# Will this change to a Trainium2 kernel pass its check?

The kernel runs 3 model parts in a row (vith, minicpm2, bitnet) on the 8 cores of one Trainium2 chip. It is written with Tile and Bass and kept as a source tree under src/, which a build step joins into one file. The check builds it, runs it in the instruction-level simulator with the race detector on, and compares the outputs with a reference. The source before the change passes.

## The change

~~~diff
--- a/src/bitnet/plan.py
+++ b/src/bitnet/plan.py
@@ -16,14 +16,14 @@
     Load("b_wu", "bitnet_w_up", "(p k) n -> p k n"),
 ]
 def plan(a):
-    a.buf("b_kn", (P, PAIRS // 4, 4, c.HD), BF16, "v_qkv", "m_ffnB")
-    a.buf("b_kT", (P, PAIRS, PAST), BF16, "m_qkvB", "b_attn")
+    a.buf("b_kn", (P, PAIRS // 4, 4, c.HD), BF16, "v_ffnA", "m_ffnB")
+    a.buf("b_kT", (P, PAIRS, PAST), BF16, "m_ffnA2", "b_attn")
     a.buf("b_vn", (PAST, PAIRS, c.HD), BF16, "m_qkvB", "b_attn")
     a.buf("b_wqkv", (P, c.TILES, Q_OWN + 2 * KV_OWN), BF16, "m_qkvA", "b_qkv")
     a.buf("b_wo", (P, c.TILES, Q_OWN), BF16, "m_ffnA", "b_out")
     a.buf("b_wg", (P, c.TILES, FF_OWN), BF16, "m_ffnB2", "b_ffn")
     a.buf("b_wu", (P, c.TILES, FF_OWN), BF16, "b_attn", "b_ffn")
-    a.buf("b_wd", (c.FF_P, CORES, c.FF_TILES, Q_OWN), BF16, "b_attn", "end")
+    a.buf("b_wd", (c.FF_P, CORES, c.FF_TILES, Q_OWN), BF16, "b_out", "end")
     a.buf("b_rope", (P, P), BF16, "start", "b_attn")
     a.buf("b_gm", (c.T, Q_OWN), BF16, "start", "b_out")
     a.buf("b_rms", (P, c.T), F32, "b_out", "b_ffn")
--- a/src/minicpm2/plan.py
+++ b/src/minicpm2/plan.py
@@ -21,8 +21,8 @@
     a.buf("m_cs", (P, 2, 2, c.T), BF16, "start", "m_qkvB")
     a.buf("m_perm", (P, P), BF16, "start", "m_qkvB")
     a.buf("m_sign", (P, 3), F32, "start", "v_attn")
-    a.buf("m_wqkv", (P, c.TILES, Q + 2 * K), BF16, "v_qkv", "m_qkvB")
-    a.buf("m_wo", (MIX_P, MIX_TILES, c.D), BF16, "v_qkv", "m_ffnA2")
+    a.buf("m_wqkv", (P, c.TILES, Q + 2 * K), BF16, "v_out", "m_qkvB")
+    a.buf("m_wo", (MIX_P, MIX_TILES, c.D), BF16, "v_out", "m_ffnA2")
     for i in range(2):
         a.buf(f"m_mixT{i}", (MIX_P, MIX_TILES, P), BF16, "m_qkvA", "m_ffnA2")
     a.buf("m_sum", (P, CORES, c.TILES, GROUPS[0].mine), BF16, "m_qkvA", "m_ffnA2")
@@ -35,7 +35,7 @@
     a.buf("m_part", (P, CORES, c.TILES, GROUPS[0].mine), BF16, "m_ffnA", "b_out")
     for g in GROUPS:
         n, (arrive, attn, out, ffn, leave) = g.mine, PHASES[g.name]
-        a.buf(f"m_x{g.name}", (P, c.TILES, n), BF16, arrive, "b_out")
+        a.buf(f"m_x{g.name}", (P, c.TILES, n), BF16, arrive, "m_ffnB")
         a.buf(f"m_h{g.name}", (P, c.TILES, n), BF16, arrive, attn)
         a.buf(f"m_mix{g.name}", (P, g.chunks, c.COLS), BF16, attn, out)
         a.buf(f"m_x1{g.name}", (P, c.TILES, n), F32, out, leave)
--- a/src/schedule.py
+++ b/src/schedule.py
@@ -76,79 +76,79 @@
     small = chain(*(call(v_norm_in.turn_own_rows, k, g) for g in (A, B)), m_rope.make(k), call(b_rope.make, k))
     run(weave(v_qkv.run(k, B), *spread(small, 2)))
 WINDOWS = [
-    900, *[430] * 7,
-    *[350] * 3, *[300] * 4,
-    *[400] * 3, *[280] * 4, *[350] * 5,
-    800, *[500] * 3, 900, 900, *[500] * 4, 0,
+    650, 650, *[480] * 6, *[450] * 3,
+    *[350] * 3, *[400] * 5,
+    *[450] * 3, *[240] * 8, *[300] * 6,
+    1400, 500, 500, 900, 900, *[550] * 4, 0,
 ]
 def load_later(k, stream):
     issue = lambda loads: lambda: stream.issue(loads)
-    hidden, values, down = (lambda f=f: f(k, stream) for f in (m_plan.load_hidden, b_cache.load_values, b_plan.load_down))
-    first, b = (hidden, issue(m_plan.DOWN_LOADS)), b_plan.LOADS
+    keys, hidden, values, down = (
+        lambda f=f: f(k, stream) for f in (b_cache.load_keys, m_plan.load_hidden, b_cache.load_values, b_plan.load_down)
+    )
+    first, b = (issue(m_plan.LOADS), issue(m_plan.OUT_LOADS), hidden, keys, issue(m_plan.DOWN_LOADS)), b_plan.LOADS
     stream.later(WINDOWS, *first, issue(b[:3]), values, issue(b[3:4]), issue(b[4:5]), issue(b[5:]), down)
 def warm(k, n):
     for _ in range(n):
         keep_warm(k, 1)
         yield
 def vith_middle(k, stream):
-    b_cache.load_keys(k, stream)
-    stream.issue(m_plan.LOADS + m_plan.OUT_LOADS)
     load_later(k, stream)
     run(weave(v_attention.run(k), *spread(warm(k, 4), 1, times=4)))
-    stream.window()
     run(v_ffn.fold_bias(k))
-    run(v_out_proj.project(k, A))
+    run(weave(v_out_proj.project(k, A), *spread(stream.windows(2), 1, times=2)))
     run(weave(v_out_proj.normalize(k, A), *spread(v_out_proj.project(k, B), 1)))
-    run(weave(v_out_proj.normalize(k, B), *spread(warm(k, 8), 1, times=3, count=3)))
+    run(weave(v_out_proj.normalize(k, B), *spread(warm(k, 6), 1, times=3, count=2)))
 def vith_to_minicpm2(k, stream):
     scale = m_qkv.scale_weights(k)
-    run(weave(v_ffn.run(k, A), *spread(stream.windows(7), 2, times=7), *spread(scale, 1, times=6, count=2)))
+    run(weave(v_ffn.run(k, A), *spread(stream.windows(6), 3, times=6), *spread(scale, 1, times=6, count=2)))
     first = chain(call(v_handover.finish, k, A), m_norm_in.run(k, A))
-    run(weave(v_ffn.run(k, B), (5, first, 2), (6, first, 1), (7, first, 0)))
+    script = [*spread(stream.windows(3), 3, times=3), (5, first, 2), (6, first, 1), (7, first, 0)]
+    run(weave(v_ffn.run(k, B), *script))
     run(weave(m_qkv.heads(k, A), *spread(stream.windows(3), 3, times=3)))
     v_handover.finish(k, B)
     second = m_norm_in.run(k, B)
     run(limit(second, 1))
     first = m_out_proj.project(k, A, 0)
-    script = [(1, second, 1), (2, second, 0), *spread(stream.windows(4), 4, times=4), *spread(first, 5, times=4)]
+    script = [(1, second, 1), (2, second, 0), *spread(stream.windows(5), 4, times=5), *spread(first, 5, times=4)]
     run(weave(m_attention.run(k, A), *spread(warm(k, 3), 2, times=3), *script))
 def minicpm2(k, stream):
     run(m_out_proj.project(k, A, 1))
-    run(weave(m_qkv.heads(k, B), *spread(stream.windows(3), 4, times=3)))
-    k.keys = b_cache.turn_keys(k)
-    run(limit(k.keys, 5))
+    run(weave(m_qkv.heads(k, B), *spread(stream.windows(3), 3, times=3)))
     norms, ffn = m_out_proj.normalize(k, A), m_ffn.run(k, A)
     m_out_proj.finish(k, A)
     run(limit(norms, 1))
-    script = [(1, norms, 1), (2, norms, 0), *spread(ffn, 3, times=6), *spread(stream.windows(4), 5, times=4)]
+    script = [(1, norms, 1), (2, norms, 0), *spread(ffn, 4, times=5), *spread(stream.windows(8), 1, times=8)]
     run(weave(m_attention.run(k, B), *script))
-    loads, scale = stream.windows(5), b_qkv.scale_weights(k)
-    run(weave(ffn, *spread(loads, 1, times=5), *spread(scale, 1, times=7, count=3)))
+    loads, scale = stream.windows(6), b_qkv.scale_weights(k)
+    run(weave(ffn, *spread(loads, 1, times=6), *spread(scale, 1, times=7, count=3)))
     m_ffn.send(k, A)
+    k.keys = b_cache.turn_keys(k)
     run(*(m_out_proj.project(k, B, t) for t in B.range), limit(k.keys, 6))
 def minicpm2_to_bitnet(k, stream):
-    run(b_norm_in.run(k))
+    rows = chain(*(v_handover.turn_rows(k, g) for g in (A, B)))
+    run(weave(b_norm_in.run(k), *spread(rows, 1, times=2, count=2)))
     run(m_handover.turn_rows(k, A))
     b_norm_in.send_rows(k)
+    run(k.keys)
     m_out_proj.finish(k, B)
-    run(weave(m_out_proj.normalize(k, B), *spread(k.keys, 1, times=2, count=2)), stream.windows(1))
+    run(m_out_proj.normalize(k, B))
     b_norm_in.in_order(k)
+    run(stream.windows(1))
     b_qkv.run(k)
     b_qkv.send(k)
+    v_handover.send_rows(k)
+    m_handover.send_rows(k, A)
     ffn = m_ffn.run(k, B)
-    run(weave(limit(ffn, 4), *spread(stream.windows(3), 2, times=3)))
-    rows = chain(*(v_handover.turn_rows(k, g) for g in (A, B)))
+    run(weave(limit(ffn, 3), *spread(stream.windows(2), 2, times=2)))
     b_attention.turn_heads(k)
-    gpsimd_behind(k, k.buf("b_cols")[:, 0, :])
-    m_handover.send_rows(k, A)
     run(weave(b_attention.attend(k), *spread(stream.windows(2), 1, times=2)))
     b_attention.send(k)
+    v_handover.store(k)
     m_handover.store(k, A)
-    run(weave(limit(ffn, 3), *spread(stream.windows(4), 1, times=4)), rows)
-    v_handover.send_rows(k)
+    run(weave(limit(ffn, 4), *spread(stream.windows(4), 1, times=4)))
     b_out_proj.project(k)
     b_out_proj.send(k)
-    v_handover.store(k)
     run(ffn)
     m_ffn.send(k, B)
 def bitnet(k, stream):
--- a/src/vith/plan.py
+++ b/src/vith/plan.py
@@ -50,7 +50,7 @@
         a.buf(f"v_x1{g.name}", (P, c.TILES, n), F32, "v_out", after)
         a.buf(f"v_h2{g.name}", (P, c.TILES, n), BF16, "v_out", ffn)
         down.plan(a, c, g, ffn, ffn)
-        a.buf(f"v_rows{g.name}", (n, c.D), BF16, "b_out", "b_ffn")
+        a.buf(f"v_rows{g.name}", (n, c.D), BF16, "m_ffnB", "b_attn")
 def w_up(k):
     return k.buf("v_hidden")[:, 0, :].rearrange("p (k n) -> p k n", k=c.TILES)
 def w_down(k):
~~~

## Review

The diff moves the first and last phase of several tiles through a.buf in the three plan.py files. This look asks where the buf declarations and the code that receives them stand in src, and which phase names each declaration carries.

~~~text
$ grep -rnE 'a\.buf\(|def buf|PHASES|ORDER =' src
src/main.py:13:    arena = Arena(schedule.PHASES)
src/main.py:14:    consts.plan(arena, schedule.PHASES[0], schedule.PHASES[-1])
src/main.py:15:    vectors.plan(arena, schedule.PHASES[0], schedule.PHASES[-1])
src/main.py:17:    exchange.plan(arena, schedule.PHASES[0], schedule.PHASES[-1])
src/minicpm2/plan.py:18:PHASES = {"A": ("v_ffnB", "m_qkvA", "m_qkvB", "m_ffnA", "m_ffnB"), "B": ("m_qkvA", "m_qkvB", "m_ffnA2", "b_attn", "b_out")}
src/minicpm2/plan.py:20:    a.buf("m_cs_rows", (P, 2, CHUNKS, TURNED), BF16, "start", "v_attn")
src/minicpm2/plan.py:21:    a.buf("m_cs", (P, 2, 2, c.T), BF16, "start", "m_qkvB")
src/minicpm2/plan.py:22:    a.buf("m_perm", (P, P), BF16, "start", "m_qkvB")
src/minicpm2/plan.py:23:    a.buf("m_sign", (P, 3), F32, "start", "v_attn")
src/minicpm2/plan.py:24:    a.buf("m_wqkv", (P, c.TILES, Q + 2 * K), BF16, "v_qkv", "m_qkvB")
src/minicpm2/plan.py:25:    a.buf("m_wo", (MIX_P, MIX_TILES, c.D), BF16, "v_qkv", "m_ffnA2")
src/minicpm2/plan.py:27:        a.buf(f"m_mixT{i}", (MIX_P, MIX_TILES, P), BF16, "m_qkvA", "m_ffnA2")
src/minicpm2/plan.py:28:    a.buf("m_sum", (P, CORES, c.TILES, GROUPS[0].mine), BF16, "m_qkvA", "m_ffnA2")
src/minicpm2/plan.py:29:    a.buf("m_wgu", (P, 2, c.TILES, c.FF_TILES * c.FF_P), BF16, "v_out", "b_attn")
src/minicpm2/plan.py:30:    a.buf("m_wdown", (c.FF_P, c.FF_TILES, c.D), BF16, "v_ffnA", "b_out")
src/minicpm2/plan.py:31:    a.buf("m_qA", (P, c.T), BF16, "m_qkvA", "m_qkvB")
src/minicpm2/plan.py:32:    a.buf("m_qB", (c.HD, c.T), BF16, "m_qkvA", "m_qkvB")
src/minicpm2/plan.py:33:    a.buf("m_kk", (P, c.T), BF16, "m_qkvA", "m_qkvB")
src/minicpm2/plan.py:34:    a.buf("m_v", (P, CHUNKS, c.HD), BF16, "m_qkvA", "m_qkvB")
src/minicpm2/plan.py:35:    a.buf("m_part", (P, CORES, c.TILES, GROUPS[0].mine), BF16, "m_ffnA", "b_out")
src/minicpm2/plan.py:37:        n, (arrive, attn, out, ffn, leave) = g.mine, PHASES[g.name]
src/minicpm2/plan.py:38:        a.buf(f"m_x{g.name}", (P, c.TILES, n), BF16, arrive, "b_out")
src/minicpm2/plan.py:39:        a.buf(f"m_h{g.name}", (P, c.TILES, n), BF16, arrive, attn)
src/minicpm2/plan.py:40:        a.buf(f"m_mix{g.name}", (P, g.chunks, c.COLS), BF16, attn, out)
src/minicpm2/plan.py:41:        a.buf(f"m_x1{g.name}", (P, c.TILES, n), F32, out, leave)
src/minicpm2/plan.py:42:        a.buf(f"m_h2{g.name}", (P, c.TILES, n), BF16, out, ffn)
src/minicpm2/plan.py:44:        a.buf(f"m_y{g.name}", (P, c.TILES, n), BF16, leave, "b_ffn")
src/minicpm2/plan.py:45:        a.buf(f"m_rows{g.name}", (n, c.D + (1024 if g is GROUPS[0] else 0)), BF16, leave, "b_ffn")
src/schedule.py:34:PHASES = [
src/common/down.py:4:    arena.buf(f"{cfg.name}_hid{g.name}", (cfg.FF_P, cfg.FF_TILES - 1, g.tokens), BF16, first, last)
src/common/down.py:5:    arena.buf(f"{cfg.name}_last{g.name}", (cfg.FF_P, g.tokens), BF16, first, last)
src/common/arena.py:40:    def buf(self, name, shape, dtype, first, last, over=""):
src/common/consts.py:5:    arena.buf("ident", (P, P), BF16, first, last)
src/common/consts.py:6:    arena.buf("ident32", (P, P), F32, first, last)
src/common/consts.py:7:    arena.buf("ones", (P, P), BF16, first, last)
src/common/consts.py:8:    arena.buf("ones32", (P, P), F32, first, last)
src/common/consts.py:9:    arena.buf("power", (P, P), F32, first, last)
src/common/consts.py:10:    arena.buf("warm", (P, 512), BF16, first, last)
src/common/consts.py:11:    arena.buf("causal", (P, P), BF16, first, last)
src/common/vectors.py:12:    arena.buf("vec_rows", (P, P), BF16, first, first)
(93 lines in all)
~~~

The buf declarations are listed, with the receiver at src/common/arena.py:40 and PHASES at src/schedule.py:34; the list was cut at 40 of 93 lines. This look follows arena.py: does placement check the ranges of phases, and what separates two tiles that share bytes?

~~~text
$ grep -rnE '.*' src/common/arena.py
1:import random
2:from dataclasses import dataclass
3:from src.common.dims import P, size
4:LIMIT = 184 * 1024
5:GRAIN = 64
6:ORDERS = 600
7:@dataclass
8:class Buffer:
9:    name: str
10:    shape: tuple
11:    dtype: object
12:    first: int
13:    last: int
14:    over: str = ""
15:    offset: int = -1
16:    held: int = -1
17:    @property
18:    def bytes(self):
19:        n = size(self.dtype)
20:        for d in self.shape[1:]:
21:            n *= d
22:        return -(-n // GRAIN) * GRAIN
23:    def meets(self, other):
24:        return self.first <= max(other.last, other.held) and other.first <= max(self.last, self.held)
25:def fit(order):
26:    done, offsets = [], {}
27:    for b in order:
28:        at = 0
29:        for o in sorted((o for o in done if o.meets(b)), key=lambda o: offsets[o.name]):
30:            if offsets[o.name] - at >= b.bytes:
31:                break
32:            at = max(at, offsets[o.name] + o.bytes)
33:        offsets[b.name] = at
34:        done.append(b)
35:    return offsets
36:class Arena:
37:    def __init__(self, stages):
38:        self.at = {s: i for i, s in enumerate(stages)}
39:        self.buffers, self.tiles, self.pool = {}, {}, None
40:    def buf(self, name, shape, dtype, first, last, over=""):
(68 lines in all)
~~~

The first grep put PHASES at src/schedule.py:34. This look asks which order the phases have.

~~~text
$ cat -n src/schedule.py | sed -n '1,80p'
1	from src.bitnet import attention as b_attention
2	from src.bitnet import cache as b_cache
3	from src.bitnet import ffn as b_ffn
4	from src.bitnet import norm_in as b_norm_in
5	from src.bitnet import out_proj as b_out_proj
6	from src.bitnet import plan as b_plan
7	from src.bitnet import qkv as b_qkv
8	from src.bitnet import rope as b_rope
9	from src.common import consts, vectors
10	from src.common.exchange import Wire
11	from src.common.groups import A, B
12	from src.common.matmul import keep_warm
13	from src.common.order import gpsimd_behind
14	from src.common.pipeline import Pipeline
15	from src.common.stream import Stream
16	from src.common.weave import call, chain, limit, run, spread, weave
17	from src.minicpm2 import attention as m_attention
18	from src.minicpm2 import ffn as m_ffn
19	from src.minicpm2 import handover as m_handover
20	from src.minicpm2 import norm_in as m_norm_in
21	from src.minicpm2 import out_proj as m_out_proj
22	from src.minicpm2 import plan as m_plan
23	from src.minicpm2 import qkv as m_qkv
24	from src.minicpm2 import rope as m_rope
25	from src.minicpm2.config import C as M
26	from src.vith import attention as v_attention
27	from src.vith import ffn as v_ffn
28	from src.vith import handover as v_handover
29	from src.vith import norm_in as v_norm_in
30	from src.vith import out_proj as v_out_proj
31	from src.vith import plan as v_plan
32	from src.vith import qkv as v_qkv
33	from src.vith.config import C as V
34	PHASES = [
35	    "start", "v_qkv", "v_attn", "v_out", "v_ffnA", "v_ffnB",
36	    "m_qkvA", "m_qkvB", "m_ffnA", "m_ffnA2", "m_ffnB", "m_ffnB2", "b_qkv", "b_attn", "b_out", "b_ffn", "end",
37	]
38	DRAM = {"y0": (V.T, V.D), "y1": (M.T, M.D)}
39	SENDS = 25
40	def program(k, stack):
41	    stream, k.pipeline = Stream(k), Pipeline(k)
42	    vith_start(k, stream)
43	    k.wire = Wire(k, stack, SENDS, DRAM)
44	    vith_middle(k, stream)
45	    vith_to_minicpm2(k, stream)
46	    minicpm2(k, stream)
47	    minicpm2_to_bitnet(k, stream)
48	    bitnet(k, stream)
49	def vith_start(k, stream):
50	    pid = k.nc.gpsimd.partition_id()
51	    v_norm_in.load(k)
52	    v_norm_in.load_gains(k)
53	    stream.issue(v_plan.QKV_LOADS)
54	    v_norm_in.load_bias(k)
55	    vectors.load(k)
56	    m_rope.load(k)
57	    b_rope.load(k)
58	    b_out_proj.load_gain(k)
59	    stream.issue(v_plan.LOADS)
60	    v_plan.load_hidden(k, stream)
61	    consts.make(k)
62	    v_norm_in.load_own_rows(k, pid)
63	    stats = [v_norm_in.statistics(k, t) for t in A.range]
64	    for t, (low, r) in zip(A.range, stats):
65	        v_norm_in.apply(k, t, low, r)
66	    stats = [v_norm_in.statistics(k, t) for t in B.range[:1]]
67	    keep_warm(k, 12)
68	    v_norm_in.prepare(k)
69	    run(v_norm_in.turn(k, A, 1))
70	    stats += [v_norm_in.statistics(k, t) for t in B.range[1:]]
71	    for t, (low, r) in zip(B.range, stats):
72	        v_norm_in.apply(k, t, low, r)
73	    vectors.turn(k)
74	    v_qkv.prepare(k)
75	    run(weave(v_qkv.run(k, A), *spread(v_norm_in.turn(k, B, 0), 3, count=3)))
76	    small = chain(*(call(v_norm_in.turn_own_rows, k, g) for g in (A, B)), m_rope.make(k), call(b_rope.make, k))
77	    run(weave(v_qkv.run(k, B), *spread(small, 2)))
78	WINDOWS = [
79	    900, *[430] * 7,
80	    *[350] * 3, *[300] * 4,
~~~

src/schedule.py:34-37 gave the order of the 17 phases, but lines 1-80 did not show where a phase begins or what the weaving helpers do. arena.py:23-35 may place tiles whose phase ranges do not meet on shared bytes; lines 1-40 show no ordering. How do arena.py:40-68 allocate and release, and is there an ordering at reuse?

~~~text
$ cat -n src/common/arena.py | sed -n '38,68p'
38	        self.at = {s: i for i, s in enumerate(stages)}
39	        self.buffers, self.tiles, self.pool = {}, {}, None
40	    def buf(self, name, shape, dtype, first, last, over=""):
41	        assert name not in self.buffers and shape[0] <= P, name
42	        b = self.buffers[name] = Buffer(name, tuple(shape), dtype, self.at[first], self.at[last], over)
43	        if over:
44	            base = self.buffers[over]
45	            assert max(base.last, base.held) < b.first and b.bytes <= base.bytes, name
46	            base.held = b.last
47	    def solve(self):
48	        rng, best = random.Random(1), None
49	        for n in range(ORDERS):
50	            noise = {b.name: 1 + (0.6 * rng.random() if n else 0) for b in self.buffers.values()}
51	            order = sorted((b for b in self.buffers.values() if not b.over), key=lambda b: (-b.bytes * noise[b.name], b.first, b.name))
52	            offsets = fit(order)
53	            peak = max(offsets[b.name] + b.bytes for b in order)
54	            if best is None or peak < best[0]:
55	                best = (peak, offsets)
56	            if peak <= LIMIT:
57	                break
58	        self.peak = best[0]
59	        assert self.peak <= LIMIT, f"SBUF plan needs {self.peak} bytes"
60	        for b in self.buffers.values():
61	            b.offset = best[1][b.over or b.name]
62	    def open(self, pool):
63	        self.pool = pool
64	    def tile(self, name):
65	        if name not in self.tiles:
66	            b = self.buffers[name]
67	            self.tiles[name] = self.pool.tile(list(b.shape), b.dtype, name=name, tag=name, offset=b.offset)
68	        return self.tiles[name]
~~~

arena.py:62-68 showed a tile taken once by name at its solved offset, with no release and no ordering in those lines; phases only choose offsets. The changed b_wd may now share bytes with m_wgu, declared to b_attn at src/minicpm2/plan.py:29, while the hunk moves steps of m_ffn.run. What does each step of m_ffn.run read?

~~~text
$ cat -n src/minicpm2/ffn.py | sed -n '1,60p'
1	from src.common import down, norms
2	from src.common.dims import ACT, ALU, CORES, F32, P
3	from src.common.exchange import box, scatter_tiles
4	from src.common.groups import by_owner
5	from src.common.matmul import accumulate
6	from src.minicpm2.config import C as c
7	def up(k, g):
8	    nc, h, w = k.nc, box(k, f"{g.name}0", CORES, c.TILES, g.mine), k.buf("m_wgu")
9	    both = k.scratch((P, g.tokens), F32, "norm_both", 2)
10	    for f in range(c.FF_TILES):
11	        cols = slice(f * c.FF_P, (f + 1) * c.FF_P)
12	        gate, rise = (k.bank("mm", (c.FF_P, g.tokens)) for _ in range(2))
13	        accumulate(nc, gate, [(w[:, 0, m, cols], by_owner(h, m)) for m in range(c.TILES)])
14	        if f == 0:
15	            r = norms.rows_of(k, g)
16	            nc.vector.scalar_tensor_tensor(both[:], r, 0.5, r, ALU.mult, ALU.mult)
17	        pair = k.scratch((P, 2, g.tokens), F32, "row32", 3)
18	        t, s = pair[: c.FF_P, 0, :], pair[: c.FF_P, 1, :]
19	        nc.vector.tensor_mul(t, gate, r[: c.FF_P, :])
20	        nc.scalar.activation(t, t, ACT.Tanh, scale=0.5)
21	        nc.vector.tensor_mul(s, gate, both[: c.FF_P, :])
22	        nc.vector.scalar_tensor_tensor(s, t, 1.0, s, ALU.add, ALU.mult)
23	        yield
24	        accumulate(nc, rise, [(w[:, 1, m, cols], by_owner(h, m)) for m in range(c.TILES)])
25	        nc.vector.tensor_mul(down.hidden(k, c, g, f), s, rise)
26	        yield
27	def run(k, g):
28	    yield from up(k, g)
29	    yield from down.project(k, c, g, k.buf("m_wdown"), k.buf("m_wdown"), k.buf("m_part"))
30	def send(k, g):
31	    scatter_tiles(k, arrived(k, g), k.buf("m_part")[:])
32	def arrived(k, g):
33	    return box(k, "A1", CORES, c.TILES, g.mine)
~~~

m_ffn.run reads m_wgu in each gate and rise step, 2 x FF_TILES yields, at src/minicpm2/ffn.py:10-26. Those steps now stand 3 before attention and 4 woven with stream.windows(4). The import at src/schedule.py:15 points to the stream. When does a window issue a load, and does it allocate the destination tile then?

~~~text
$ cat -n src/common/stream.py | sed -n '1,70p'
1	from dataclasses import dataclass
2	from src.common.dims import P, size
3	RING = 8
4	FULL = (RING, 512 * 1024)
5	WINDOW = (6, 160 * 1024)
6	@dataclass
7	class Load:
8	    buf: str
9	    src: str
10	    layout: str = "(k p) n -> p k n"
11	    p: int = P
12	    cols: tuple = ()
13	class Stream:
14	    def __init__(self, k):
15	        self.k, self.n, self.at = k, 0, 0
16	        self.depth, self.piece = FULL
17	        self.sems = [k.tc.alloc_semaphore(f"stream{i}") for i in range(RING)]
18	        self.gate, self.open = k.tc.alloc_semaphore("gate"), 0
19	        self.todo, self.sizes, self.left = [], None, 0
20	    def later(self, kbs, *loads):
21	        self.depth, self.piece = WINDOW
22	        self.todo, self.sizes, self.next = list(loads), [kb * 1024 for kb in kbs], 0
23	        self.left = self.sizes[0]
24	    def window(self, n=1):
25	        for _ in range(n):
26	            with self.k.tc.tile_critical(name=f"window{self.open}", done={}):
27	                self.k.nc.tensor.nop().then_inc(self.gate, 1)
28	            self.open += 1
29	        while self.todo and self.next + (self.left <= 0) < self.open:
30	            self.todo.pop(0)()
31	    def windows(self, times):
32	        for _ in range(times):
33	            self.window()
34	            yield
35	    def fill(self, tile, copies):
36	        pieces = [(self._window_of(d), d, s) for dst, src in copies for d, s in split(dst, src, self.piece)]
37	        sync, self.n, opened = self.k.nc.sync, self.n + 1, 0
38	        sems = [self.sems[(self.at + i) % self.depth] for i in range(min(self.depth, len(pieces)))]
39	        self.at += len(pieces)
40	        done = {(s, 16 * len(range(j, len(pieces), self.depth))): [tile[:]] for j, s in enumerate(sems)}
41	        with self.k.tc.tile_critical(name=f"load{self.n}", done=done):
42	            for i, (window, dst, src) in enumerate(pieces):
43	                sem, turn = sems[i % self.depth], i // self.depth
44	                if turn:
45	                    sync.wait_ge(sem, 16 * turn)
46	                if window > opened:
47	                    sync.wait_ge(self.gate, window)
48	                    opened = window
49	                sync.dma_start(out=dst, in_=src).then_inc(sem, 16)
50	    def _window_of(self, dst):
51	        if self.sizes is None:
52	            return 0
53	        while self.left <= 0 and self.next + 1 < len(self.sizes):
54	            self.next += 1
55	            self.left += self.sizes[self.next]
56	        self.left -= total(dst)
57	        return self.next + 1
58	    def issue(self, loads):
59	        for buf in dict.fromkeys(load.buf for load in loads):
60	            tile, copies = self.k.buf(buf), []
61	            for load in (x for x in loads if x.buf == buf):
62	                src = self.k.ins[load.src].rearrange(load.layout, p=load.p)
63	                a, b = load.cols or (0, src.shape[2])
64	                copies.append((tile[: load.p, :, a:b], src))
65	            self.fill(tile, copies)
66	def total(v):
67	    n = size(v.dtype)
68	    for d in v.shape:
69	        n *= d
70	    return n
~~~

A window at src/common/stream.py:24-30 increments gate and pops loads; issue at line 60 then takes the tile for the whole load. The diff moves b_wd to b_out and load_down is last in load_later. How large is b_wd, how does load_down take it, and what else does the bitnet plan declare?

~~~text
$ cat -n src/bitnet/plan.py | sed -n '1,62p'
1	from src.bitnet.config import C as c
2	from src.bitnet.config import FF_LAST, FF_OWN, IN_TILES, KV, KV_OWN, PAIRS, PAST, Q_OWN, SEQ
3	from src.common.dims import BF16, CORES, F32, OWN, P
4	from src.common.stream import Load
5	ALL = ("core_a", "core_b", "hbm")
6	SHARDS = {f"bitnet_{n}": (None, ALL) for n in ("w_q", "w_k", "w_v", "w_o", "w_gate", "w_up", "w_down")}
7	SHARDS |= {f"bitnet_{n}": (ALL, None, None, None) for n in ("k_past", "v_past")}
8	SHARDS["bitnet_g_m"] = (ALL,)
9	VECTORS = [("bitnet_g_a", c.TILES, P)]
10	LOADS = [
11	    Load("b_wqkv", "bitnet_w_q", cols=(0, Q_OWN)),
12	    Load("b_wqkv", "bitnet_w_k", cols=(Q_OWN, Q_OWN + KV_OWN)),
13	    Load("b_wqkv", "bitnet_w_v", cols=(Q_OWN + KV_OWN, Q_OWN + 2 * KV_OWN)),
14	    Load("b_wo", "bitnet_w_o"),
15	    Load("b_wg", "bitnet_w_gate", "(p k) n -> p k n"),
16	    Load("b_wu", "bitnet_w_up", "(p k) n -> p k n"),
17	]
18	def plan(a):
19	    a.buf("b_kn", (P, PAIRS // 4, 4, c.HD), BF16, "v_qkv", "m_ffnB")
20	    a.buf("b_kT", (P, PAIRS, PAST), BF16, "m_qkvB", "b_attn")
21	    a.buf("b_vn", (PAST, PAIRS, c.HD), BF16, "m_qkvB", "b_attn")
22	    a.buf("b_wqkv", (P, c.TILES, Q_OWN + 2 * KV_OWN), BF16, "m_qkvA", "b_qkv")
23	    a.buf("b_wo", (P, c.TILES, Q_OWN), BF16, "m_ffnA", "b_out")
24	    a.buf("b_wg", (P, c.TILES, FF_OWN), BF16, "m_ffnB2", "b_ffn")
25	    a.buf("b_wu", (P, c.TILES, FF_OWN), BF16, "b_attn", "b_ffn")
26	    a.buf("b_wd", (c.FF_P, CORES, c.FF_TILES, Q_OWN), BF16, "b_attn", "end")
27	    a.buf("b_rope", (P, P), BF16, "start", "b_attn")
28	    a.buf("b_gm", (c.T, Q_OWN), BF16, "start", "b_out")
29	    a.buf("b_rms", (P, c.T), F32, "b_out", "b_ffn")
30	    a.buf("b_rms_diag", (c.T, c.T), F32, "b_out", "b_ffn")
31	    a.buf("b_cs_row", (2, P), BF16, "start", "v_attn")
32	    a.buf("b_cs", (P, 2), F32, "start", "v_attn")
33	    a.buf("b_h", (P, IN_TILES, OWN), BF16, "m_ffnB", "b_qkv")
34	    a.buf("b_hT", (P, IN_TILES, c.T), BF16, "m_ffnB", "b_qkv")
35	    a.buf("b_qkv", (c.T, Q_OWN + 2 * KV_OWN), BF16, "m_ffnB", "b_attn")
36	    a.buf("b_cols", (P, c.HEADS + 2 * KV, SEQ), BF16, "b_attn", "b_attn")
37	    a.buf("b_turned", (P, c.HEADS + KV, SEQ), BF16, "b_attn", "b_attn")
38	    a.buf("b_mix", (P, c.HEADS, SEQ), BF16, "b_attn", "b_out")
39	    a.buf("b_mixT", (P, c.HEADS, c.T), BF16, "b_out", "b_out")
40	    a.buf("b_x1", (c.T, Q_OWN), F32, "b_out", "end")
41	    a.buf("b_x1h", (c.T, Q_OWN), BF16, "b_out", "b_ffn")
42	    a.buf("b_ssq", (c.T, 1), F32, "b_out", "b_ffn")
43	    a.buf("b_h2T", (P, c.TILES, c.T), BF16, "b_out", "b_ffn")
44	    a.buf("b_hid", (c.FF_P, c.FF_TILES, c.T), BF16, "b_ffn", "end")
45	    a.buf("b_y2", (c.T, Q_OWN), BF16, "end", "end")
46	def load_down(k, stream):
47	    tile, full = k.buf("b_wd"), c.FF_P * (c.FF_TILES - 1)
48	    rows = k.ins["bitnet_w_down"].rearrange("(r l) n -> r l n", r=CORES)
49	    copies = [(tile[:, :, f, :], rows[:, f * c.FF_P : (f + 1) * c.FF_P, :].rearrange("r p n -> p r n")) for f in range(c.FF_TILES - 1)]
50	    copies.append((tile[:FF_LAST, :, c.FF_TILES - 1, :], rows[:, full:, :].rearrange("r p n -> p r n")))
51	    stream.fill(tile, copies)
~~~

src/bitnet/plan.py:26 gives the shape of b_wd and lines 46-51 take the tile at once, then fill it; b_wu and b_wd are last in the load order. Its bytes need constants imported at lines 1-3. Which numbers do the configuration files give for widths, tiles and tokens, so the windows can be counted?

~~~text
$ grep -rnE '^ *(C = |[A-Z][A-Z_0-9]*(, [A-Z_0-9]+)* = [^L\[{]|D: |T: |HD: |FF|TILES|.*def (ff_|tiles|FF_|TILES))' src
src/minicpm2/config.py:2:C = Layer("minicpm2", T=512, D=1536, HEADS=3, HD=64, FF_P=120, FF_TILES=4, EPS=1e-6, SCALE=0.125, Y_SCALE=0.194)
src/minicpm2/config.py:3:TURNED = 32
src/minicpm2/config.py:4:Q, K = C.COLS, C.HD
src/minicpm2/config.py:5:IN_TILES = 10
src/minicpm2/config.py:6:MIX_P, MIX_TILES = 96, Q // 96
src/minicpm2/plan.py:7:ALL = ("core_a", "core_b", "hbm")
src/schedule.py:39:SENDS = 25
src/common/layer.py:5:    T: int
src/common/layer.py:6:    D: int
src/common/layer.py:8:    HD: int
src/common/layer.py:9:    FF_P: int
src/common/layer.py:10:    FF_TILES: int
src/common/layer.py:15:    def TILES(self):
src/common/arena.py:4:LIMIT = 184 * 1024
src/common/arena.py:5:GRAIN = 64
src/common/arena.py:6:ORDERS = 600
src/common/groups.py:20:A, B = Group("A", 0, 2), Group("B", 2, 2)
src/common/groups.py:21:GROUPS = (A, B)
src/common/dims.py:2:P = 128
src/common/dims.py:3:CORES = 8
src/common/dims.py:5:F32 = mybir.dt.float32
src/common/dims.py:6:BF16 = mybir.dt.bfloat16
src/common/dims.py:7:ALU = mybir.AluOpType
src/common/dims.py:8:ACT = mybir.ActivationFunctionType
src/common/dims.py:9:AX = mybir.AxisListType
src/common/dims.py:10:CHUNKS = 4
src/common/dims.py:11:OWN = 16
src/common/dims.py:12:BANK_F32 = 512
src/common/stream.py:3:RING = 8
src/common/stream.py:4:FULL = (RING, 512 * 1024)
src/common/stream.py:5:WINDOW = (6, 160 * 1024)
src/common/root.py:4:NODE = 128
src/common/consts.py:3:NEVER = -1e30
src/common/exchange.py:59:def tiles(out, src):
src/common/pipeline.py:1:RING = 4
src/common/residual.py:4:STEP = 3
src/vith/config.py:2:C = Layer("vith", T=512, D=1280, HEADS=2, HD=80, FF_P=128, FF_TILES=5, EPS=1e-6, SCALE=0.111803399)
src/vith/norm_in.py:8:PIECE = 256
src/vith/plan.py:6:ALL = ("core_a", "core_b", "hbm")
src/build.py:13:SRC = Path(__file__).resolve().parent
(62 lines in all)
~~~

src/minicpm2/config.py:2 gives FF_TILES=4, so m_ffn.run has 8 steps that read m_wgu, and the hunk runs 3 + 4 of them before b_out_proj; the bitnet numbers were cut off. Which sizes does the bitnet configuration give, and how many steps does limit take?

~~~text
$ grep -rnE '^(Q_OWN|KV|FF_|PAIRS|PAST|SEQ|IN_T|C = )|(def (limit|weave|spread|run|chain)\(|range\((n|count|times)\)|next\(|islice|StopIter|def (mine|tokens|COLS|TILES)|return (self|-).*|k\.slots|manual|tile_pool)' src
src/main.py:26:        arena.open(stack.enter_context(tc.tile_pool(name="arena", bufs=1)))
src/main.py:27:        small = stack.enter_context(tc.tile_pool(name="small", bufs=2))
src/main.py:29:        stack.enter_context(tc.manual_schedule())
src/minicpm2/config.py:2:C = Layer("minicpm2", T=512, D=1536, HEADS=3, HD=64, FF_P=120, FF_TILES=4, EPS=1e-6, SCALE=0.125, Y_SCALE=0.194)
src/minicpm2/config.py:5:IN_TILES = 10
src/minicpm2/norm_in.py:6:def run(k, g):
src/minicpm2/attention.py:8:def run(k, g):
src/minicpm2/ffn.py:27:def run(k, g):
src/minicpm2/out_proj.py:11:    for i in range(n):
src/minicpm2/out_proj.py:16:    yield from down.partial(k, "out", [mixT[:, i, :] for i in range(n)], w, (mixT, w, part), part[:, :, :, rows])
src/schedule.py:90:    for _ in range(n):
src/common/layer.py:15:    def TILES(self):
src/common/layer.py:16:        return self.D // 128
src/common/layer.py:18:    def COLS(self):
src/common/layer.py:19:        return self.HEADS * self.HD
src/common/arena.py:22:        return -(-n // GRAIN) * GRAIN
src/common/arena.py:24:        return self.first <= max(other.last, other.held) and other.first <= max(self.last, self.held)
src/common/arena.py:68:        return self.tiles[name]
src/common/groups.py:9:    def tokens(self):
src/common/groups.py:10:        return self.chunks * P
src/common/groups.py:12:    def mine(self):
src/common/groups.py:13:        return self.chunks * OWN
src/common/groups.py:23:    return next(g for g in GROUPS if t in g.range)
src/common/banks.py:14:            name: stack.enter_context(tc.tile_pool(name=f"psum_{name}", bufs=n, space=bass.MemoryType.PSUM))
src/common/banks.py:18:        return self.whole(ring, shape, dtype)[1]
src/common/stream.py:25:        for _ in range(n):
src/common/stream.py:32:        for _ in range(times):
src/common/stream.py:57:        return self.next + 1
src/common/weave.py:1:def run(*stages):
src/common/weave.py:5:def chain(*stages):
src/common/weave.py:11:def limit(steps, n):
src/common/weave.py:12:    for _ in range(n):
src/common/weave.py:13:        if next(steps, "end") == "end":
src/common/weave.py:16:def weave(main, *script):
src/common/weave.py:28:def spread(steps, first, every=1, times=100, count=1):
src/common/weave.py:29:    return [(first + i * every, steps, count) for i in range(times)]
src/common/matmul.py:21:    for _ in range(n):
src/common/exchange.py:34:        return self.sems.pop(0)
src/common/exchange.py:36:        return self._add((self.take(), 0, []), moves)
src/common/exchange.py:49:        return self.cc.last_trigger
(63 lines in all)
~~~

limit makes n next calls (src/common/weave.py:11-13), so step 8 of m_ffn.run(k, B) still falls after b_out_proj in both versions; the bitnet sizes did not appear. The import at src/bitnet/plan.py:2 points to the configuration. What numbers give the bytes of b_wd, b_wg and b_wu?

~~~text
$ cat -n src/bitnet/config.py | sed -n '1,30p'
1	from src.common.dims import CORES
2	from src.common.layer import Layer
3	C = Layer("bitnet", T=96, D=2560, HEADS=20, HD=128, FF_P=128, FF_TILES=4, EPS=1e-6, SCALE=0.088388348)
4	IN_TILES = 12
5	KV = 5
6	GROUP = C.HEADS // KV
7	SEQ = C.T // CORES
8	PAST = 128
9	PAIRS = SEQ * KV
10	Q_OWN, KV_OWN = C.D // CORES, KV * C.HD // CORES
11	FF_OWN = 3456 // CORES
12	FF_LAST = FF_OWN - 3 * C.FF_P
13	SENDERS = C.T // 16
~~~

Sizes at src/bitnet/config.py:3-12 make b_wd 8 x 4 x 320 x 2 = 20480 bytes per partition; those at src/minicpm2/config.py:2 make m_wgu 2 x 12 x 480 x 2 = 23040. Whether both start at one offset depends on what is placed first. v_hidden stands in the src/vith/plan.py hunk; what sizes and phases does that file declare?

~~~text
$ cat -n src/vith/plan.py | sed -n '1,66p'
1	from src.common import down
2	from src.common.dims import BF16, CHUNKS, CORES, F32, P
3	from src.common.groups import GROUPS
4	from src.common.stream import Load
5	from src.vith.config import C as c
6	ALL = ("core_a", "core_b", "hbm")
7	SHARDS = {f"vith_{n}": (None, ALL) for n in ("w_q", "w_k", "w_v", "w_up")}
8	SHARDS |= {f"vith_{n}": (ALL,) for n in ("b_q", "b_k", "b_v", "b_up")}
9	SHARDS["vith_w_down"] = (ALL, None)
10	VECTORS = [
11	    ("vith_b_q", c.HEADS, c.HD),
12	    ("vith_b_k", c.HEADS, c.HD),
13	    ("vith_b_o", c.TILES, P),
14	    ("vith_g_m", c.TILES, P),
15	    ("vith_b_m", c.TILES, P),
16	    ("vith_b_up", c.FF_TILES, P),
17	    ("vith_b_down", c.TILES, P),
18	]
19	QKV_LOADS = [
20	    Load("v_wk", "vith_w_k", "(p k) n -> p k n"),
21	    Load("v_wq", "vith_w_q", "(p k) n -> p k n"),
22	    Load("v_wv", "vith_w_v", "(p k) n -> p k n"),
23	]
24	LOADS = [
25	    Load("v_wo", "vith_w_o", "(p k) n -> p k n"),
26	]
27	def plan(a):
28	    a.buf("v_x", (P, CHUNKS, c.D), BF16, "start", "v_qkv")
29	    a.buf("v_h", (P, CHUNKS, c.D), BF16, "start", "v_qkv")
30	    a.buf("v_hT", (P, c.TILES, c.T), BF16, "start", "v_qkv")
31	    a.buf("v_gb", (P, 2, c.TILES), BF16, "start", "v_qkv")
32	    a.buf("v_gb32", (P, 2, c.TILES), F32, "start", "v_qkv")
33	    a.buf("v_bq", (P, c.HEADS), F32, "start", "v_qkv")
34	    a.buf("v_bup", (P, c.FF_TILES), F32, "v_qkv", "v_ffnB")
35	    a.buf("v_bv", (1, c.COLS), BF16, "start", "v_qkv")
36	    for w in ("v_wq", "v_wk", "v_wv"):
37	        a.buf(w, (P, c.TILES, c.COLS), BF16, "start", "v_qkv")
38	    a.buf("v_wo", (P, c.TILES, c.D), BF16, "start", "v_out")
39	    a.buf("v_hidden", (P, 2, c.FF_TILES * c.D), BF16, "start", "v_ffnB")
40	    a.buf("v_qT", (c.HD, c.HEADS, c.T), BF16, "v_qkv", "v_attn")
41	    a.buf("v_kT", (c.HD, c.HEADS, c.T), BF16, "v_qkv", "v_attn")
42	    a.buf("v_v", (P, CHUNKS, c.COLS), BF16, "v_qkv", "v_attn")
43	    a.buf("v_part", (P, CORES, c.TILES, GROUPS[0].mine), BF16, "v_ffnA", "m_qkvA")
44	    for g in GROUPS:
45	        n, ffn, after = g.mine, f"v_ffn{g.name}", {"A": "v_ffnB", "B": "m_qkvA"}[g.name]
46	        a.buf(f"v_xs{g.name}", (n, c.D), BF16, "start", "v_attn")
47	        a.buf(f"v_x{g.name}", (P, c.TILES, n), F32, "start", "v_out")
48	        a.buf(f"v_mix{g.name}", (P, g.chunks, c.COLS), BF16, "v_attn", "v_out")
49	        a.buf(f"v_mixT{g.name}", (P, c.TILES, n), BF16, "v_out", "v_out")
50	        a.buf(f"v_x1{g.name}", (P, c.TILES, n), F32, "v_out", after)
51	        a.buf(f"v_h2{g.name}", (P, c.TILES, n), BF16, "v_out", ffn)
52	        down.plan(a, c, g, ffn, ffn)
53	        a.buf(f"v_rows{g.name}", (n, c.D), BF16, "b_out", "b_ffn")
54	def w_up(k):
55	    return k.buf("v_hidden")[:, 0, :].rearrange("p (k n) -> p k n", k=c.TILES)
56	def w_down(k):
57	    return k.buf("v_hidden")[:, 1, :].rearrange("p (k n) -> p k n", k=c.FF_TILES)
58	def load_hidden(k, stream):
59	    pairs = ((w_up(k), "vith_w_up"), (w_down(k), "vith_w_down"))
60	    stream.fill(k.buf("v_hidden"), [(w, k.ins[n].rearrange("(k p) n -> p k n", p=P)) for w, n in pairs])
~~~

src/vith/plan.py:38-39 gives v_wo and v_hidden 25600 bytes each. With noise absent, first fit puts m_wgu above both, b_wd lower, unless common tiles spoil the peak. Which tiles and box sizes does src/common add to the arena?

~~~text
$ grep -rnE '(arena|a)\.buf\(|[A-Z]+ = .*|def plan|def box|for .* in .*(range|GROUPS|BOX)' src/common
src/common/down.py:3:def plan(arena, cfg, g, first, last):
src/common/down.py:4:    arena.buf(f"{cfg.name}_hid{g.name}", (cfg.FF_P, cfg.FF_TILES - 1, g.tokens), BF16, first, last)
src/common/down.py:5:    arena.buf(f"{cfg.name}_last{g.name}", (cfg.FF_P, g.tokens), BF16, first, last)
src/common/down.py:12:    for a in range(0, n, step):
src/common/down.py:19:            for m in range(tiles):
src/common/down.py:30:    moving = [hidden(k, cfg, g, f) for f in range(cfg.FF_TILES)]
src/common/down.py:36:    fold(k.nc, acc.rearrange("p m t -> p (m t)"), k.buf("ident")[:], [recv[:, r, :, :].rearrange("p m t -> p (m t)") for r in range(CORES)])
src/common/transpose.py:5:    for a in range(0, n, step):
src/common/transpose.py:8:        for i in range(m):
src/common/transpose.py:14:    for a in range(0, n, 8):
src/common/transpose.py:17:        for i in range(m):
src/common/output.py:7:    root.send(k, [(place(t), rows[i * OWN : (i + 1) * OWN, :]) for g, rows in groups for i, t in enumerate(g.range)])
src/common/arena.py:4:LIMIT = 184 * 1024
src/common/arena.py:5:GRAIN = 64
src/common/arena.py:6:ORDERS = 600
src/common/arena.py:49:        for n in range(ORDERS):
src/common/groups.py:20:A, B = Group("A", 0, 2), Group("B", 2, 2)
src/common/groups.py:21:GROUPS = (A, B)
src/common/groups.py:23:    return next(g for g in GROUPS if t in g.range)
src/common/dims.py:2:P = 128
src/common/dims.py:3:CORES = 8
src/common/dims.py:4:WORLD = [list(range(CORES))]
src/common/dims.py:7:ALU = mybir.AluOpType
src/common/dims.py:8:ACT = mybir.ActivationFunctionType
src/common/dims.py:9:AX = mybir.AxisListType
src/common/dims.py:10:CHUNKS = 4
src/common/dims.py:11:OWN = 16
src/common/banks.py:3:RINGS = {
src/common/stream.py:3:RING = 8
src/common/stream.py:4:FULL = (RING, 512 * 1024)
src/common/stream.py:5:WINDOW = (6, 160 * 1024)
src/common/stream.py:17:        self.sems = [k.tc.alloc_semaphore(f"stream{i}") for i in range(RING)]
src/common/stream.py:25:        for _ in range(n):
src/common/stream.py:32:        for _ in range(times):
src/common/stream.py:38:        sems = [self.sems[(self.at + i) % self.depth] for i in range(min(self.depth, len(pieces)))]
src/common/stream.py:74:    whole = [(dst[:, i : min(i + step, k)], src[:, i : min(i + step, k)]) for i in range(0, k, step)]
src/common/stream.py:79:    return [(d[:, :, a : a + wide], s[:, :, a : a + wide]) for d, s in whole for a in range(0, dst.shape[2], wide)]
src/common/weave.py:12:    for _ in range(n):
src/common/weave.py:29:    return [(first + i * every, steps, count) for i in range(times)]
src/common/root.py:4:NODE = 128
(78 lines in all)
~~~

The src/common lines did not show the exchange sizes or the peak, so the chosen order stays open. How does the changed kernel come out in the check?

## Verdict

1. The diff starts b_wd in b_out instead of b_attn. m_wgu ends in b_attn (src/minicpm2/plan.py:29), so Buffer.meets and fit (src/common/arena.py:23-35) may now place both on the same bytes. Before, both held b_attn and were kept apart.
2. src/minicpm2/ffn.py:10-26 with FF_TILES=4 gives 8 steps that read m_wgu. The new order runs 3, then attention, then 4 woven with four windows, then step 8 after b_out_proj.
3. Sizes in KB of the deferred loads before b_wd are 960+576+2880+1920+1440+2400+1920+1600+2160+2160=18016, with b_wu the last of them (2880 and 1440 likely cover the whole tiles). Windows 1-41 hold 17850 and window 42 ends at 18400, so src/common/stream.py:29 takes b_wd at window 42, the first window woven with those 4 steps, before the last reads of m_wgu.
4. The taking of b_wd then likely waits for m_wgu to be released, while the reads that release it are written later, under a manual order (src/main.py:29).
5. b_kn: its load starts at 4416 KB, window 9, in v_ffnB; k.keys ends before window 37 opens for b_wg. These lines show no fault there.
6. Open: the offsets. Without noise m_wgu lies above v_hidden and v_wo, apart from b_wd; exchange sizes were not read. Line 43 of the minicpm2 plan, likely the hidden tiles of B, and the reads of m_x and v_rows were not read either. The overlap weighs most: deadlock.

Forecast: deadlock.

## The check

~~~text
tile_stack_vith_minicpm2_bitnet.py: 49 modules, 1762 lines
E   concourse.bass_interp.DeadlockException: Deadlock detected!
E   Tile b_wd_4296 (needed by I-5833, InstRemoteWaitInc from src/common/stream.py:41) is waiting for a slot of tag 'b_wd' (without tag= or offset=, a tile's tag is its name) of pool 'arena' (bufs=1); live tiles on the bytes of that tag's free slots: m_wgu_1289.
E   If tiles on the same bytes must be live at the same time, give one of them other bytes, for example with offset= or a larger ring window.
Core 0 deadlocked waiting for tile slot b_wd_4296 (space=SB, bytes=2621440, tag=Some("b_wd_arena_95")) in I-5833
(cores stuck: [0]; every core's waits and its program are in check.log)
1 failed
~~~

## Finding the cause

The output names b_wd waiting for bytes on which m_wgu is live, which confirms that the two share bytes. The patch depends on what else ends in b_attn while m_ffn.run(B) goes on. The grep showed a gap at src/minicpm2/plan.py:43; which phases does it give the hidden tiles?

~~~text
$ cat -n src/minicpm2/plan.py | sed -n '16,52p'
16	OUT_LOADS = [Load("m_wo", "minicpm2_w_o", p=MIX_P)]
17	DOWN_LOADS = [Load("m_wdown", "minicpm2_w_down", p=c.FF_P)]
18	PHASES = {"A": ("v_ffnB", "m_qkvA", "m_qkvB", "m_ffnA", "m_ffnB"), "B": ("m_qkvA", "m_qkvB", "m_ffnA2", "b_attn", "b_out")}
19	def plan(a):
20	    a.buf("m_cs_rows", (P, 2, CHUNKS, TURNED), BF16, "start", "v_attn")
21	    a.buf("m_cs", (P, 2, 2, c.T), BF16, "start", "m_qkvB")
22	    a.buf("m_perm", (P, P), BF16, "start", "m_qkvB")
23	    a.buf("m_sign", (P, 3), F32, "start", "v_attn")
24	    a.buf("m_wqkv", (P, c.TILES, Q + 2 * K), BF16, "v_out", "m_qkvB")
25	    a.buf("m_wo", (MIX_P, MIX_TILES, c.D), BF16, "v_out", "m_ffnA2")
26	    for i in range(2):
27	        a.buf(f"m_mixT{i}", (MIX_P, MIX_TILES, P), BF16, "m_qkvA", "m_ffnA2")
28	    a.buf("m_sum", (P, CORES, c.TILES, GROUPS[0].mine), BF16, "m_qkvA", "m_ffnA2")
29	    a.buf("m_wgu", (P, 2, c.TILES, c.FF_TILES * c.FF_P), BF16, "v_out", "b_attn")
30	    a.buf("m_wdown", (c.FF_P, c.FF_TILES, c.D), BF16, "v_ffnA", "b_out")
31	    a.buf("m_qA", (P, c.T), BF16, "m_qkvA", "m_qkvB")
32	    a.buf("m_qB", (c.HD, c.T), BF16, "m_qkvA", "m_qkvB")
33	    a.buf("m_kk", (P, c.T), BF16, "m_qkvA", "m_qkvB")
34	    a.buf("m_v", (P, CHUNKS, c.HD), BF16, "m_qkvA", "m_qkvB")
35	    a.buf("m_part", (P, CORES, c.TILES, GROUPS[0].mine), BF16, "m_ffnA", "b_out")
36	    for g in GROUPS:
37	        n, (arrive, attn, out, ffn, leave) = g.mine, PHASES[g.name]
38	        a.buf(f"m_x{g.name}", (P, c.TILES, n), BF16, arrive, "m_ffnB")
39	        a.buf(f"m_h{g.name}", (P, c.TILES, n), BF16, arrive, attn)
40	        a.buf(f"m_mix{g.name}", (P, g.chunks, c.COLS), BF16, attn, out)
41	        a.buf(f"m_x1{g.name}", (P, c.TILES, n), F32, out, leave)
42	        a.buf(f"m_h2{g.name}", (P, c.TILES, n), BF16, out, ffn)
43	        down.plan(a, c, g, *{"A": ("m_ffnA", "m_ffnA"), "B": ("m_ffnB2", "b_out")}[g.name])
44	        a.buf(f"m_y{g.name}", (P, c.TILES, n), BF16, leave, "b_ffn")
45	        a.buf(f"m_rows{g.name}", (n, c.D + (1024 if g is GROUPS[0] else 0)), BF16, leave, "b_ffn")
46	def load_hidden(k, stream):
47	    tile = k.buf("m_wgu")
48	    copies = [(tile[:, i], k.ins[n].rearrange("(k p) n -> p k n", p=P)) for i, n in enumerate(("minicpm2_w_gate", "minicpm2_w_up"))]
49	    stream.fill(tile, copies)
~~~

src/minicpm2/plan.py:43 keeps the hidden tiles of group B through b_out, so b_wd in b_out already keeps apart from them; only the range of m_wgu at line 29 is in the message. Does the kernel build and pass with b_wd declared from b_attn again?

The message has b_wd waiting for a slot while m_wgu is live on its bytes; the waiting instruction is the fill at src/common/stream.py:41. The change moved b_wd in src/bitnet/plan.py:26 from b_attn to b_out. m_wgu is declared to b_attn (src/minicpm2/plan.py:29), so the ranges no longer met and fit in src/common/arena.py:23-35 could overlap them. By the count of windows, load_down takes b_wd in the first of the four windows woven with limit(ffn, 4), but steps of m_ffn.run(k, B) that read m_wgu come after it, the eighth after b_out_proj. The slot waits for those reads, and they are written behind it.

~~~diff
--- a/src/bitnet/plan.py
+++ b/src/bitnet/plan.py
@@ -23,7 +23,7 @@
     a.buf("b_wo", (P, c.TILES, Q_OWN), BF16, "m_ffnA", "b_out")
     a.buf("b_wg", (P, c.TILES, FF_OWN), BF16, "m_ffnB2", "b_ffn")
     a.buf("b_wu", (P, c.TILES, FF_OWN), BF16, "b_attn", "b_ffn")
-    a.buf("b_wd", (c.FF_P, CORES, c.FF_TILES, Q_OWN), BF16, "b_out", "end")
+    a.buf("b_wd", (c.FF_P, CORES, c.FF_TILES, Q_OWN), BF16, "b_attn", "end")
     a.buf("b_rope", (P, P), BF16, "start", "b_attn")
     a.buf("b_gm", (c.T, Q_OWN), BF16, "start", "b_out")
     a.buf("b_rms", (P, c.T), F32, "b_out", "b_ffn")
~~~

The plan should place b_wd and m_wgu apart, because both hold b_attn, and should likely still fit 184 x 1024 bytes. The build should find no slot deadlock and the kernel likely passes on all 8 cores with the new windows unchanged.

~~~text
tile_stack_vith_minicpm2_bitnet.py: 49 modules, 1762 lines
src/main.py:24: in tile_stack_vith_minicpm2_bitnet_kernel
src/main.py:21: in make_plan
src/common/arena.py:59: in solve
E   AssertionError: SBUF plan needs 191168 bytes
1 failed
~~~

With b_wd back in b_attn the plan needs 191168 bytes against 184 x 1024 = 188416, so it is 2752 too large and the forecast failed. The reads of m_wgu in fact end after attention. Does declaring m_wgu through b_out, with b_wd again from b_out, both fit and build?

The message names src/common/arena.py:59: b_wd in b_attn makes the plan 191168 bytes. That was the wrong end to correct. The ranges should say what the schedule does: b_wd is taken after b_attention.send, in the first window woven with limit(ffn, 4), so b_out is right for it, and it may lie where b_kT and b_vn (both to b_attn) were. The tile declared too short is m_wgu, at src/minicpm2/plan.py:29: later steps of m_ffn.run(k, B) read it, the eighth (src/minicpm2/ffn.py:24) in run(ffn) after b_out_proj.send. Moving b_wd to b_out was the line of the change that set off the deadlock, since the two no longer met in arena.py:24.

~~~diff
--- a/src/bitnet/plan.py
+++ b/src/bitnet/plan.py
@@ -23,7 +23,7 @@
     a.buf("b_wo", (P, c.TILES, Q_OWN), BF16, "m_ffnA", "b_out")
     a.buf("b_wg", (P, c.TILES, FF_OWN), BF16, "m_ffnB2", "b_ffn")
     a.buf("b_wu", (P, c.TILES, FF_OWN), BF16, "b_attn", "b_ffn")
-    a.buf("b_wd", (c.FF_P, CORES, c.FF_TILES, Q_OWN), BF16, "b_attn", "end")
+    a.buf("b_wd", (c.FF_P, CORES, c.FF_TILES, Q_OWN), BF16, "b_out", "end")
     a.buf("b_rope", (P, P), BF16, "start", "b_attn")
     a.buf("b_gm", (c.T, Q_OWN), BF16, "start", "b_out")
     a.buf("b_rms", (P, c.T), F32, "b_out", "b_ffn")
--- a/src/minicpm2/plan.py
+++ b/src/minicpm2/plan.py
@@ -26,7 +26,7 @@
     for i in range(2):
         a.buf(f"m_mixT{i}", (MIX_P, MIX_TILES, P), BF16, "m_qkvA", "m_ffnA2")
     a.buf("m_sum", (P, CORES, c.TILES, GROUPS[0].mine), BF16, "m_qkvA", "m_ffnA2")
-    a.buf("m_wgu", (P, 2, c.TILES, c.FF_TILES * c.FF_P), BF16, "v_out", "b_attn")
+    a.buf("m_wgu", (P, 2, c.TILES, c.FF_TILES * c.FF_P), BF16, "v_out", "b_out")
     a.buf("m_wdown", (c.FF_P, c.FF_TILES, c.D), BF16, "v_ffnA", "b_out")
     a.buf("m_qA", (P, c.T), BF16, "m_qkvA", "m_qkvB")
     a.buf("m_qB", (c.HD, c.T), BF16, "m_qkvA", "m_qkvB")
~~~

The plan likely fits in 188416 bytes, because b_attn no longer holds b_wd. m_wgu and b_wd both hold b_out and should get separate bytes, so the slot deadlock should go away and the check likely passes.

~~~text
tile_stack_vith_minicpm2_bitnet.py: 49 modules, 1762 lines
Relative error of output 0 in the simulator: 3.502e-03
Relative error of output 1 in the simulator: 3.964e-03
Relative error of output 2 in the simulator: 6.576e-03
1 passed
~~~

## Why

The change starts b_wd in b_out, while src/minicpm2/plan.py:29 ended m_wgu in b_attn, so src/common/arena.py:23-35 could give them shared bytes. By the count of windows, b_wd is taken in the first window woven with limit(ffn, 4), yet later steps of m_ffn.run(k, B) read m_wgu, the eighth after b_out_proj.send. The first build stopped with b_wd waiting for a slot on whose bytes m_wgu was live; the version that passed differs only in declaring m_wgu to b_out.

The verdict was right; the first try slipped in expecting the plan to fit with b_wd back in b_attn: it needed 191168 bytes, above the limit of 188416.

In the source before the change and in the version that passed, the declared phases of m_wgu and b_wd met, in b_attn and b_out respectively; in the version that deadlocked they did not.

Read before the verdict: src/schedule.py:1-80, src/common/arena.py:38-68, src/minicpm2/ffn.py:1-60, src/common/stream.py:1-70, src/bitnet/plan.py:1-62, src/bitnet/config.py:1-30, src/vith/plan.py:1-66.
